# Will this change to a Trainium2 kernel pass its check?

The kernel runs 3 model parts in a row (wan, longf, mobilellm) on the 8 cores of one Trainium2 chip. It is written with Tile and Bass and kept as a source tree under src/, which a build step joins into one file. The check builds it, runs it in the instruction-level simulator with the race detector on, and compares the outputs with a reference. The source before the change passes.

## The change

~~~diff
--- a/src/common/exchange.py
+++ b/src/common/exchange.py
@@ -81,6 +81,27 @@
                 engine.wait_ge(t.line.sent, t.leave)
             engine.clobber_nop([engine.lower_ap(s if _is_ap(s) else s[:]) for s in srcs])
             engine.nop().then_inc(gone, 1)
+    def report(self, arena):
+        nc = self.nc
+        if not hasattr(self, "rep"):
+            self.rep_sent = self.tc.alloc_semaphore("rep_sent", fresh=True)
+            self.rep_n = 0
+            self.rep_dst, self.rep_src = arena["rep_dst"], arena["rep_src"]
+            nc.gpsimd.memset(self.rep_src[:], 0.0)
+        self.rep_n += 1
+        self.rep = [None] + [self.tc.alloc_semaphore(f"rep{q}_{self.rep_n}_recv", fresh=True) for q in range(1, 8)]
+        posted = self.local("posted")
+        with self.tc.tile_critical(done={(posted, 1): [self.rep_dst, self.rep_src]}):
+            for arm in nc.gpsimd.switch_core_id(n=N_ARMS):
+                r = arm.logical % RANKS
+                if r == 0:
+                    for q in (1, 2, 3, 4, 5, 6, 7):
+                        nc.gpsimd.wait_ge(self.rep[q], 1)
+                    nc.gpsimd.sem_inc(self.rep_sent, 1)
+                else:
+                    nc.gpsimd.remote_dma(self.rep_dst[r:r + 1, 8 * self.rep_n - 8:8 * self.rep_n], self.rep_src[0:1, :], remote_sem=self.rep[r], local_sem=self.rep_sent, **self._peer(arm, r, 0, 1))
+            nc.gpsimd.nop().then_inc(posted, 1)
+        self.open["rep"] = Transfer(Line(None, self.rep_sent), 0, self.rep_n, [], [self.rep_src])
     def clear(self, tiles):
         cleared = self.local("cleared")
         with self.tc.tile_critical(done={(cleared, 1): tiles}):
--- a/src/longf/handover.py
+++ b/src/longf/handover.py
@@ -14,7 +14,9 @@
     def table(r):
         g, s = divmod(r, 2)
         return [Send(2 * to + s, dst[:, b:b + n], blocks[:, here:here + n]) for to, b, here, n in pieces(g, 256, 160, FIRST)]
-    return ctx.net.post("l_in", table, [dst], [blocks])
+    t = ctx.net.post("l_in", table, [dst], [blocks])
+    ctx.net.report(ctx.arena)
+    return t
 def receive(ctx, sent):
     nc, x, dst = ctx.nc, ctx.arena["l_x"], ctx.arena["l_in"]
     ctx.net.land(sent, nc.vector)
--- a/src/wan/layer.py
+++ b/src/wan/layer.py
@@ -36,6 +36,7 @@
     yield from proj.heads(ctx, "w_k", lambda k: a["hT"][:, :, k, :], lambda i: vec.col("g_kn", i), lambda i: a["bg"][:, 6 + i:7 + i],
                           lambda i: vec.col("b_k", i), sq, done)
     t = proj.post_key_sums(ctx, "kstat", sq, "kstat", "kstat_in")
+    ctx.net.report(a)
     start.more_vectors(ctx)
     start.source_vectors(ctx)
     fetch_more()
@@ -52,6 +53,7 @@
     yield from proj.values(ctx, "w_v", lambda t, k: a["hT"][:, t, k, :], a["v_own"])
     ctx.v_sent = ctx.net.gather("v", *ctx.v_in, a["v_own"])
     clear_first(ctx)
+    ctx.net.report(a)
     ctx.arrivals = [*ctx.net.forward(ctx.k_sent), *ctx.net.forward(ctx.v_sent)]
     yield
 def queries(ctx):
@@ -104,6 +106,7 @@
                    [(gate, None), (pieces, None)], [(out[0], 1)], [(out[0], 1), (keep, 1)], [(out[0], 1), (keep, 1)], [(out[0], 1), (keep, None)]):
         play((look, 1), *beside, (look, 1))
     play((out[0], None), (query[0], 1))
+    net.report(a)
     net.retire(nc.tensor, "k_near", "k_far", "k_hop", "v_near", "v_far", "v_hop")
     mix2, xb2 = [a.next("mixT") for _ in range(2)], [a.next("x2") for _ in range(2)]
     seek = [cross.attend(ctx, t, cq[t], stat[t], stat_in[t], rc[t], mix2[t]) for t in range(2)]
@@ -116,6 +119,7 @@
          (seek[1], 3), (out2[0], 1), (seek[1], 1), (out2[0], 1), (seek[1], 1), (out2[0], 1), (norm[0], 1), (seek[1], 1), (norm[0], 1),
          (seek[1], None), (out2[1], 1), (norm[0], 2), (out2[1], 1), (norm[0], 1), (out2[1], 1), (norm[0], 1), (out2[1], 1),
          (norm[0], 1))
+    net.report(a)
     up = [ffn.up(ctx, t, h2[t]) for t in range(2)]
     play((up[0], 1), (out2[1], 2), (up[0], 1), (out2[1], 1), (norm[1], 1), (up[0], 1), (norm[1], 3),
          (up[0], 1), (norm[1], None), (up[0], None), (up[1], 1), (ffn.halve(ctx, 0, xb2[0]), None), (prepare, 1),
--- a/src/wan/plan.py
+++ b/src/wan/plan.py
@@ -16,7 +16,7 @@
         Buf("mod_own", (128, 6), F32, s, "w_att", copies=2), Buf("mod_rows", (6, 128), F32, s, "w_att", copies=2),
         Buf("mods_rows", (48, 128), F32, s, "w_att", copies=2), Buf("mods", (128, 72), F32, s, "w_down"),
         Buf("mod_plus", (128, 2, KT), F32, s, "w_up"), Buf("mod_bias", (128, 3, KT), F32, s, "w_down"),
-        *(Buf(f"x_rows{t}", (128, 1536), BF16, s, "w_q") for t in range(2)), Buf("hello", (1, 8), F32, s, "m_out", copies=2), Buf("n_rows", (128, 2, 1536), BF16, s, "w_mod"),
+        *(Buf(f"x_rows{t}", (128, 1536), BF16, s, "w_q") for t in range(2)), Buf("hello", (1, 8), F32, s, "m_out", copies=2), Buf("rep_dst", (8, 64), F32, s, "m_out"), Buf("rep_src", (1, 8), F32, s, "m_out"), Buf("n_rows", (128, 2, 1536), BF16, s, "w_mod"),
         Buf("bn", (128, 2, 3, 6), F32, s, s), Buf("mv", (128, 2, 2), F32, s, s),
         Buf("nT", (128, 2, KT, 128), BF16, s, "w_mod"),
         Buf("memT", (128, KT, MEM), BF16, "w_att", "w_att"),
~~~

## Review

The change adds a report method to the exchange file, five uses of it and two buffers. This read asks how the existing methods in src/common/exchange.py define the ranks, the peers, the semaphores and the open transfers.

~~~text
$ cat -n src/common/exchange.py | sed -n '1,80p'
1	from dataclasses import dataclass
2	from concourse.replica_groups import get_cc_xor_peer_info
3	N_ARMS = 128
4	RANKS = 8
5	@dataclass
6	class Send:
7	    to: int
8	    out: object
9	    src: object
10	    engines: int = 16
11	    def count(self, rank):
12	        return min(self.engines, 16 if (self.to ^ rank) < 4 else 8)
13	@dataclass
14	class Line:
15	    recv: object
16	    sent: object
17	    arrived: int = 0
18	    left: int = 0
19	@dataclass
20	class Transfer:
21	    line: Line
22	    arrive: int
23	    leave: int
24	    dsts: list
25	    srcs: list
26	def _mask(full, n):
27	    bits = [b for b in range(16) if full >> b & 1][:n]
28	    return sum(1 << b for b in bits)
29	class Net:
30	    def __init__(self, tc):
31	        self.tc, self.nc, self.open, self.shared = tc, tc.nc, {}, {}
32	        self.lines, self.turn, self.pairs, self.owed = 0, 0, [[], []], []
33	    def _peer(self, arm, rank, to, n):
34	        p = get_cc_xor_peer_info(arm.logical, rank ^ to, node_id_4=arm.node_id_4)
35	        return dict(pid=p.peer_pid, routing_id=p.peer_routing_id, dma_engine_mask=_mask(p.peer_dma_mask, n))
36	    def local(self, name):
37	        if name not in self.shared:
38	            self.shared[name] = self.tc.alloc_semaphore("net_" + name)
39	        return self.shared[name]
40	    def line(self, name):
41	        self.lines += 1
42	        return Line(*(self.tc.alloc_semaphore(f"{name}{self.lines}_{end}", fresh=True) for end in ("recv", "sent")))
43	    def post(self, name, table, dsts, srcs, after=None, line=None):
44	        nc = self.nc
45	        sends = {r: table(r) for r in range(RANKS)}
46	        arrive = {r: sum(s.count(q) for q in sends for s in sends[q] if s.to == r) for r in range(RANKS)}
47	        leave = {r: sum(s.count(r) for s in sends[r]) for r in range(RANKS)}
48	        line = line or self.line(name)
49	        all_in, all_out = max(arrive.values()), max(leave.values())
50	        line.arrived, line.left = line.arrived + all_in, line.left + all_out
51	        t = Transfer(line, line.arrived, line.left, dsts, srcs)
52	        posted = self.local("posted")
53	        with self.tc.tile_critical(done={(posted, 1): srcs + dsts}):
54	            if after is not None:
55	                nc.gpsimd.wait_ge(after.line.recv, after.arrive)
56	            for arm in nc.gpsimd.switch_core_id(n=N_ARMS):
57	                r = arm.logical % RANKS
58	                for s in sends[r]:
59	                    nc.gpsimd.remote_dma(s.out, s.src, remote_sem=line.recv, local_sem=line.sent, **self._peer(arm, r, s.to, s.count(r)))
60	                for sem, short in ((line.recv, all_in - arrive[r]), (line.sent, all_out - leave[r])):
61	                    if short:
62	                        nc.gpsimd.sem_inc(sem, short)
63	            nc.gpsimd.nop().then_inc(posted, 1)
64	        self.open[name] = t
65	        return t
66	    def land(self, t, engine):
67	        here = self.local(f"here_{engine.engine.name}")
68	        with self.tc.tile_critical(done={(here, 1): t.dsts}):
69	            engine.wait_ge(t.line.recv, t.arrive)
70	            engine.clobber_nop([engine.lower_ap(d if _is_ap(d) else d[:]) for d in t.dsts])
71	            engine.nop().then_inc(here, 1)
72	        t.dsts = []
73	    def owe(self, name):
74	        self.owed.append(name)
75	    def retire(self, engine, *names):
76	        names, self.owed = [*self.owed, *names], []
77	        ts = [self.open.pop(name) for name in names]
78	        srcs, gone = [s for t in ts for s in t.srcs], self.local(f"gone_{engine.engine.name}")
79	        with self.tc.tile_critical(done={(gone, 1): srcs}):
80	            for t in ts:
~~~

Lines 43 to 65 showed that post sends from gpsimd and waits there for a receive if a transfer is given as after (lines 54 and 55); land (line 66) and retire (line 75) wait on the engine passed to them. In report, rank 0 waits on gpsimd itself. What do clear, forward and gather do?

~~~text
$ cat -n src/common/exchange.py | sed -n '80,159p'
80	            for t in ts:
81	                engine.wait_ge(t.line.sent, t.leave)
82	            engine.clobber_nop([engine.lower_ap(s if _is_ap(s) else s[:]) for s in srcs])
83	            engine.nop().then_inc(gone, 1)
84	    def clear(self, tiles):
85	        cleared = self.local("cleared")
86	        with self.tc.tile_critical(done={(cleared, 1): tiles}):
87	            for t in tiles:
88	                last = self.nc.gpsimd.memset(t[:], 0.0)
89	            last.then_inc(cleared, 1)
90	            self.nc.gpsimd.wait_ge(cleared, 1)
91	    def hello(self, arena):
92	        dst, src = arena.next("hello"), arena.next("hello")
93	        self.nc.gpsimd.memset(src[:], 0.0)
94	        return self.swap("hello", dst, src)
95	    def swap(self, name, dst, src, line=None):
96	        return self.post(name, lambda r: [Send(r ^ 1, dst[:], src[:])], [dst], [src], line=line)
97	    def pair_lines(self, n):
98	        mine = self.pairs[self.turn]
99	        self.turn = 1 - self.turn
100	        while len(mine) < n:
101	            mine.append(self.line("pair"))
102	        return mine[:n]
103	    def gather(self, name, near, far, hop, src):
104	        far_t = self.post(name + "_far", lambda r: [Send(r ^ 4, far[:], src[:])], [far], [src])
105	        near_t = self.post(name + "_near", lambda r: [Send(r ^ 2, near[:], src[:])], [near], [src])
106	        return name, far, hop, near_t, far_t
107	    def forward(self, gathered):
108	        name, far, hop, near_t, far_t = gathered
109	        hop_t = self.post(name + "_hop", lambda r: [Send(r ^ 2, hop[:], far[:])], [hop], [far], after=far_t)
110	        return near_t, far_t, hop_t
111	def _is_ap(x):
112	    return hasattr(x, "ap")
~~~

The hazards in view are a gpsimd wait of rank 0 that blocks its own later sends, the count on rep_sent, the fresh semaphores, the bytes of rep_dst and rep_src, and the open entry. Where does src/ use the network methods?

~~~text
$ grep -rnE 'net\.(post|land|retire|owe|clear|gather|forward|report|finish|close|drain|open)|Net\(' src
src/wan/proj.py:42:    ctx.net.land(t, nc.vector)
src/wan/proj.py:44:    ctx.net.owe(name)
src/wan/proj.py:55:    ctx.net.land(t, nc.vector)
src/wan/proj.py:57:    ctx.net.owe(name)
src/wan/output.py:19:    return ctx.net.post("y0", table, [hold[:, :]], [src])
src/wan/layer.py:48:    ctx.k_sent = ctx.net.gather("k", *ctx.k_in, a["k_own"])
src/wan/layer.py:53:    ctx.v_sent = ctx.net.gather("v", *ctx.v_in, a["v_own"])
src/wan/layer.py:55:    ctx.arrivals = [*ctx.net.forward(ctx.k_sent), *ctx.net.forward(ctx.v_sent)]
src/wan/layer.py:79:    ctx.net.owe("source")
src/wan/layer.py:93:        net.land(t, nc.tensor)
src/wan/layer.py:102:        net.land(t, nc.tensor)
src/wan/layer.py:107:    net.retire(nc.tensor, "k_near", "k_far", "k_hop", "v_near", "v_far", "v_hop")
src/wan/source.py:54:    return ctx.net.post("source", table, [ck, cv, sums], [a["ck_part"], a["cv_part"], a["ck_sum"]])
src/wan/source.py:57:    ctx.net.land(sent, nc.vector)
src/wan/mod.py:33:    ctx.mod_sent = n, dst, ctx.net.post(f"mod{n}", lambda r: [Send(q, dst[n * r:n * r + n, :], rows[0:n], 8) for q in range(RANKS)], [dst], [rows])
src/wan/mod.py:37:    ctx.net.land(t, engine)
src/wan/mod.py:44:    ctx.net.owe(f"mod{n}")
src/mobilellm/handover.py:15:    return ctx.net.post("m_in", table, [dst], [blocks])
src/mobilellm/handover.py:19:    ctx.net.land(sent, nc.scalar)
src/mobilellm/handover.py:44:    return ctx.net.post("m_rows", table, [dst], [src])
src/mobilellm/layer.py:15:    ctx.net.clear(ctx.m_kv_in)
src/mobilellm/layer.py:25:    ctx.m_rows_sent.append(ctx.net.post(f"y2{c}", table, [hold], [y]))
src/mobilellm/layer.py:31:    ctx.m_share_sent = ctx.net.post("y2share", table, [both], [share])
src/mobilellm/layer.py:34:    ctx.net.land(ctx.m_share_sent, nc.vector)
src/mobilellm/layer.py:37:        ctx.net.land(t, ctx.nc.sync)
src/mobilellm/layer.py:44:    net.land(ctx.m_sent, nc.tensor)
src/mobilellm/layer.py:45:    net.retire(nc.tensor, "m_in", "m_rows")
src/mobilellm/layer.py:47:    net.retire(nc.tensor, "m_kv")
src/mobilellm/layer.py:48:    net.land(rows_sent, nc.vector)
src/mobilellm/qkv.py:46:    ctx.m_sent = ctx.net.post("m_kv", table, list(ctx.m_kv_in), [kv])
src/schedule.py:29:    ctx.net, ctx.tables = Net(tc), Tables(nc)
src/schedule.py:48:                ctx.net.land(t, nc.sync)
src/schedule.py:52:    ctx.net.retire(nc.sync, *list(ctx.net.open))
src/common/residual.py:9:        net.land(t, ctx.nc.vector)
src/common/residual.py:18:            net.retire(ctx.nc.vector, *(f"{name}.{i}" for i in range(chunks)))
src/longf/handover.py:17:    return ctx.net.post("l_in", table, [dst], [blocks])
src/longf/handover.py:20:    ctx.net.land(sent, nc.vector)
src/longf/output.py:17:    return ctx.net.post("y1", table, [hold[:, :]], [rows])
src/longf/layer.py:18:    net.land(ctx.halo_k, nc.tensor)
src/longf/layer.py:22:    net.land(ctx.halo_v, nc.tensor)
(45 lines in all)
~~~

The lines of clear showed a wait on gpsimd, and the grep showed src/schedule.py line 52 retiring every remaining open entry on sync. This read asks how src/schedule.py runs the layers, and when the run ends.

~~~text
$ cat -n src/schedule.py | sed -n '1,60p'
1	from src.common import consts
2	from src.common.arena import Arena, Banks
3	from src.common.context import Ctx
4	from src.common.exchange import Net
5	from src.common.order import chain
6	from src.common.rank0 import store
7	from src.common.stream import Stream, ring_bufs
8	from src.common.tables import Tables
9	from src.common.types import BF16
10	from src.longf import handover as longf_handover
11	from src.longf import layer as longf
12	from src.longf import output as longf_output
13	from src.longf import plan as longf_plan
14	from src.longf import qkv as longf_qkv
15	from src.longf import start as longf_start
16	from src.mobilellm import handover as mobilellm_handover
17	from src.mobilellm import layer as mobilellm
18	from src.mobilellm import plan as mobilellm_plan
19	from src.mobilellm import start as mobilellm_start
20	from src.wan import layer as wan
21	from src.wan import output as wan_output
22	from src.wan import plan as wan_plan
23	from src.wan import start as wan_start
24	def run(tc, ins, outs, sbuf, psum):
25	    nc = tc.nc
26	    stages = wan_plan.STAGES + longf_plan.STAGES + mobilellm_plan.STAGES
27	    arena = Arena(sbuf, [*ring_bufs(stages, "w_cross"), *consts.bufs(stages), *wan_plan.bufs(), *longf_plan.bufs(stages[0]), *mobilellm_plan.bufs(stages[0])], stages)
28	    ctx = Ctx(nc, tc, ins, outs, arena, Banks(psum))
29	    ctx.net, ctx.tables = Net(tc), Tables(nc)
30	    holds = [nc.dram_tensor(f"y{i}_hold", shape, BF16) for i, shape in enumerate(([1024, 1536], [640, 768]))]
31	    with tc.manual_schedule():
32	        wan_start.tokens(ctx)
33	        ctx.rank = nc.partition_id()
34	        ctx.stream = Stream(tc, arena, wan_plan.loads(ins, ctx.rank) + longf_plan.loads(ins) + mobilellm_plan.loads(ins), "w_up.4")
35	        ctx.consts = consts.Consts(ctx)
36	        handed = []
37	        rest = wan.run(ctx, lambda c: (longf_qkv.halo_buffers(c), mobilellm.clear_first(c)), lambda: (longf_start.fetches(ctx), mobilellm_start.fetches(ctx)),
38	                chain(longf.prepare(ctx), mobilellm.prepare(ctx)), lambda: handed.append(longf_handover.send(ctx)))
39	        mobilellm.clear_shares(ctx)
40	        longf.run(ctx, handed[0], chain(rest, wan_output.rows(ctx)), lambda: handed.append(mobilellm_handover.send_columns(ctx)))
41	        longf_output.rows(ctx)
42	        rows = mobilellm_handover.send_rows(ctx)
43	        h = mobilellm_handover.columns(ctx, handed[1])
44	        held = wan_output.send(ctx, holds[0]), longf_output.send(ctx, holds[1])
45	        def stores():
46	            ctx.stream.ahead(99)
47	            for i, t in enumerate(held):
48	                ctx.net.land(t, nc.sync)
49	                store(ctx, outs[i][:, :], holds[i][:, :])
50	        mobilellm.run(ctx, h, rows, stores)
51	        mobilellm.store_rows(ctx)
52	    ctx.net.retire(nc.sync, *list(ctx.net.open))
~~~

The retire in src/wan/layer.py stands at line 107. This read asks what is emitted after the third and fourth report sites.

~~~text
$ cat -n src/wan/layer.py | sed -n '80,145p'
80	    yield
81	def run(ctx, clear_first, fetch_more, prepare, half_done):
82	    a, net, nc = ctx.arena, ctx.net, ctx.nc
83	    ctx.k_in, ctx.v_in, ctx.sums = [a.next("k_in") for _ in range(3)], [a.next("v_in") for _ in range(3)], {}
84	    res = [a.next("x0h") for _ in range(2)]
85	    begin(ctx)
86	    k, v, small = keys(ctx, fetch_more), values(ctx, clear_first), after_keys(ctx, res)
87	    play((k, 1), (small, 1), (k, HEADS + 1), (small, 1), (v, 2), (k, None), (v, None), (small, 1), (queries(ctx), None), (small, None))
88	    ctx.stream.hold(net, ctx.arrivals[-1])
89	    ctx.vecs["wan"].turn(TURN)
90	    proj.query_scale(ctx, "q", ctx.q_sums, a["qstat"], a["qstat_in"], a["rq"])
91	    own, pieces, gate, keep = mod.own_part(ctx, ["w_mod_b.0", "w_mod_b.1"]), source_positions(ctx), before_out(ctx), source_norm(ctx)
92	    for t in ctx.arrivals[:3]:
93	        net.land(t, nc.tensor)
94	    k_tiles = [a["k_own"], *ctx.k_in]
95	    v_rows = [v[:, t, :] for v in (a["v_own"], *ctx.v_in) for t in range(2)]
96	    mix, xb, cq, stat, stat_in, rc = ([a.next(n) for _ in range(2)] for n in ("mixT", "x1", "cqT", "cstat", "cstat_in", "rc"))
97	    look = attention.attend(ctx, k_tiles, v_rows, mix)
98	    out = [reduce.attention_out(ctx, t, (0, 1), "w_o", mix[t], xb[t], "in_o", half_res=res[t], scale=2, bias_row=0) for t in range(2)]
99	    query = [cross.queries(ctx, t, xb[t], cq[t], stat[t], stat_in[t]) for t in range(2)]
100	    play((look, 6))
101	    for t in ctx.arrivals[3:]:
102	        net.land(t, nc.tensor)
103	    for beside in ([], [(own, 2)], [(own, None), (pieces, 1)], [(pieces, 1)], [(pieces, 2)], [(pieces, 3)], [(pieces, 2)], [(gate, 1), (pieces, 1)],
104	                   [(gate, None), (pieces, None)], [(out[0], 1)], [(out[0], 1), (keep, 1)], [(out[0], 1), (keep, 1)], [(out[0], 1), (keep, None)]):
105	        play((look, 1), *beside, (look, 1))
106	    play((out[0], None), (query[0], 1))
107	    net.retire(nc.tensor, "k_near", "k_far", "k_hop", "v_near", "v_far", "v_hop")
108	    mix2, xb2 = [a.next("mixT") for _ in range(2)], [a.next("x2") for _ in range(2)]
109	    seek = [cross.attend(ctx, t, cq[t], stat[t], stat_in[t], rc[t], mix2[t]) for t in range(2)]
110	    out2 = [reduce.attention_out(ctx, t, (0, 1), "w_co", mix2[t], xb2[t], "in_co", res=xb[t], bias_row=2) for t in range(2)]
111	    h2 = [a.next("h2T") for _ in range(2)]
112	    norm = [ffn.norm(ctx, xb2[t], h2[t]) for t in range(2)]
113	    play((query[0], 1), (out[1], 1), (query[0], 2), (out[1], 1), (query[0], 1), (out[1], 1), (seek[0], 1), (out[1], 1), (seek[0], 3),
114	         (out[1], 1), (seek[0], 1), (out[1], 1), (seek[0], 1), (out[1], 1), (query[1], 1), (seek[0], 1), (query[1], 2), (seek[0], None),
115	         (out2[0], 1), (query[1], 1), (out2[0], 1), (query[1], 1), (out2[0], 1), (seek[1], 1), (out2[0], 1),
116	         (seek[1], 3), (out2[0], 1), (seek[1], 1), (out2[0], 1), (seek[1], 1), (out2[0], 1), (norm[0], 1), (seek[1], 1), (norm[0], 1),
117	         (seek[1], None), (out2[1], 1), (norm[0], 2), (out2[1], 1), (norm[0], 1), (out2[1], 1), (norm[0], 1), (out2[1], 1),
118	         (norm[0], 1))
119	    up = [ffn.up(ctx, t, h2[t]) for t in range(2)]
120	    play((up[0], 1), (out2[1], 2), (up[0], 1), (out2[1], 1), (norm[1], 1), (up[0], 1), (norm[1], 3),
121	         (up[0], 1), (norm[1], None), (up[0], None), (up[1], 1), (ffn.halve(ctx, 0, xb2[0]), None), (prepare, 1),
122	         (up[1], 1), (ffn.halve(ctx, 1, xb2[1]), None), (prepare, None), (up[1], None))
123	    down = ffn.down(ctx, half_done)
124	    play((down, 6))
125	    return down
~~~

src/schedule.py showed retire of all open entries after the last stage, and the diff shows hello with the lifetime the new buffers get. Line 2 of src/schedule.py imports the arena from src/common/arena.py. How does it place buffers, and does the subscript used in report allocate a tile or only look one up?

~~~text
$ cat -n src/common/arena.py | sed -n '1,80p'
1	from dataclasses import dataclass
2	from concourse import mybir
3	BANK = 2048
4	LIMIT = 212_800
5	@dataclass(frozen=True)
6	class Buf:
7	    name: str
8	    shape: tuple
9	    dtype: object
10	    first: str
11	    last: str
12	    copies: int = 1
13	    @property
14	    def slot_bytes(self):
15	        n = 1
16	        for d in self.shape[1:]:
17	            n *= d
18	        return -(-n * mybir.dt.size(self.dtype) // 32) * 32
19	    @property
20	    def bytes(self):
21	        return self.slot_bytes * self.copies
22	def place(bufs, stages):
23	    at = {s: i for i, s in enumerate(stages)}
24	    span = {b.name: (at[b.first], at[b.last]) for b in bufs}
25	    long = lambda b: 1 + span[b.name][1] - span[b.name][0]
26	    for key in (lambda b: -b.bytes * long(b), lambda b: -b.bytes * long(b) ** 2, lambda b: -b.bytes * long(b) ** 0.5,
27	                lambda b: (-long(b), -b.bytes), lambda b: -b.bytes, lambda b: (span[b.name][0], -b.bytes)):
28	        placed, lost = _lowest(sorted(bufs, key=key), span)
29	        if not lost:
30	            return placed
31	    raise AssertionError(f"SBUF plan: no room for {lost}")
32	def _lowest(bufs, span):
33	    placed = {}
34	    for b in bufs:
35	        lo, hi = span[b.name]
36	        assert lo <= hi, b.name
37	        taken = sorted((placed[o.name], placed[o.name] + o.bytes) for o in bufs
38	                       if o.name in placed and span[o.name][0] <= hi and lo <= span[o.name][1])
39	        off = 0
40	        for a, z in taken:
41	            if off + b.bytes <= a:
42	                break
43	            off = max(off, z)
44	        if off + b.bytes > LIMIT:
45	            return placed, b.name
46	        placed[b.name] = off
47	    return placed, None
48	class Arena:
49	    def __init__(self, pool, bufs, stages):
50	        self.pool, self.bufs = pool, {b.name: b for b in bufs}
51	        assert len(self.bufs) == len(bufs), "two buffers of one name"
52	        self.offsets, self.made, self.turn = place(bufs, stages), {}, {}
53	    def __getitem__(self, name):
54	        if name not in self.made:
55	            self.made[name] = self.next(name)
56	        return self.made[name]
57	    def next(self, name):
58	        b = self.bufs[name]
59	        turn = self.turn[name] = self.turn.get(name, -1) + 1
60	        off = self.offsets[name] + b.slot_bytes * (turn % b.copies)
61	        return self.pool.tile(list(b.shape), b.dtype, name=f"{name}_{turn}", offset=off)
62	class Banks:
63	    def __init__(self, pool):
64	        self.pool, self.turn, self.count = pool, {}, 0
65	    def take(self, ring, shape, dtype):
66	        turn = self.turn[ring] = self.turn.get(ring, -1) + 1
67	        self.count += 1
68	        bank = ring[turn % len(ring)]
69	        return self.pool.tile(list(shape), dtype, name=f"ps{self.count}", offset=bank * BANK)
~~~

src/common/arena.py lines 53 to 56 allocate a tile once and reuse it, and lines 37 to 46 keep live spans apart. The report sends with a mask of one engine and counts one arrival. Where is remote_dma defined?

~~~text
$ grep -rnE 'def remote_dma\(|def switch_core_id|poison set|def tile_critical|def manual_schedule|def sem_inc|def wait_ge' lib/concourse
(library or docs, not printed)
~~~

One of the hits was lib/concourse/tile.py line 1108, the remote_dma of a collective block, which calls nc.gpsimd.remote_dma. What does it add to the semaphores with a mask of one engine?

~~~text
$ cat -n lib/concourse/tile.py | sed -n '1100,1175p'
(library or docs, not printed)
~~~

These lines state no count for remote_dma; in src/common/exchange.py lines 11, 12, 46 and 59, post counts on as many arrivals as it asks engines of the mask. The five reports take 35 fresh ids and rep_sent. Which other lines of src/ take a line, a swap or a fetch semaphore?

~~~text
$ grep -rnE '\.swap\(|\.line\(|pair_lines|\.post\(|\.gather\(|fetch\(|SLOTS|MORE|post_key_sums|row_sums\(|line=|\.forward\(|hello\(' src
src/wan/proj.py:34:def post_key_sums(ctx, name, sq, stat, stat_in):
src/wan/proj.py:39:    return ctx.net.swap(name, a[stat_in], a[stat])
src/wan/proj.py:46:def row_sums(ctx, ring, name, sq, stat, stat_in, tokens):
src/wan/proj.py:52:    return ctx.net.swap(name, stat_in, stat)
src/wan/cross.py:35:    ctx.sums[t] = ctx.net.swap(f"cq{t}", stat_in, stat)
src/wan/output.py:19:    return ctx.net.post("y0", table, [hold[:, :]], [src])
src/wan/layer.py:9:    hello = ctx.net.hello(ctx.arena)
src/wan/layer.py:38:    t = proj.post_key_sums(ctx, "kstat", sq, "kstat", "kstat_in")
src/wan/layer.py:48:    ctx.k_sent = ctx.net.gather("k", *ctx.k_in, a["k_own"])
src/wan/layer.py:53:    ctx.v_sent = ctx.net.gather("v", *ctx.v_in, a["v_own"])
src/wan/layer.py:55:    ctx.arrivals = [*ctx.net.forward(ctx.k_sent), *ctx.net.forward(ctx.v_sent)]
src/wan/layer.py:64:    ctx.q_sums = proj.row_sums(ctx, TURN, "q", sq, a["qstat"], a["qstat_in"], [slice(0, 128), slice(128, 256)])
src/wan/start.py:10:        fetch(ctx, ctx.nc.scalar, f"x{t}", [(x[:], ctx.ins["wan_x"][128 * t:128 * t + 128, :])], [x])
src/wan/start.py:13:    fetch(ctx, nc.scalar, "cond", [(a["cond_rows"][:], ins["wan_cond"].rearrange("o (t p) -> (o t) p", p=128))], [a["cond_rows"]])
src/wan/start.py:18:    fetch(ctx, ctx.nc.scalar, "cs", [(a["cs_rows"][:, i], ctx.ins[n].rearrange("(t p) e -> p t e", p=128)) for i, n in enumerate(("wan_cos", "wan_sin"))], [a["cs_rows"]])
src/wan/source.py:54:    return ctx.net.post("source", table, [ck, cv, sums], [a["ck_part"], a["cv_part"], a["ck_sum"]])
src/wan/mod.py:33:    ctx.mod_sent = n, dst, ctx.net.post(f"mod{n}", lambda r: [Send(q, dst[n * r:n * r + n, :], rows[0:n], 8) for q in range(RANKS)], [dst], [rows])
src/mobilellm/handover.py:15:    return ctx.net.post("m_in", table, [dst], [blocks])
src/mobilellm/handover.py:44:    return ctx.net.post("m_rows", table, [dst], [src])
src/mobilellm/layer.py:25:    ctx.m_rows_sent.append(ctx.net.post(f"y2{c}", table, [hold], [y]))
src/mobilellm/layer.py:31:    ctx.m_share_sent = ctx.net.post("y2share", table, [both], [share])
src/mobilellm/start.py:10:    fetch(ctx, nc.sync, "m_cs", [(a["m_cs"][:, i, :], ins["mobilellm_" + n][:, :]) for i, n in enumerate(("cos", "sin"))], [a["m_cs"]])
src/mobilellm/start.py:17:    fetch(ctx, nc.sync, "m_edge", [(edge[:], src[bass.ds(ctx.rank, 1), :, :].rearrange("o p c -> (o p) c"))], [edge])
src/mobilellm/qkv.py:46:    ctx.m_sent = ctx.net.post("m_kv", table, list(ctx.m_kv_in), [kv])
src/common/stream.py:4:SLOTS, MORE = 10, 3
src/common/stream.py:6:    return [Buf("ring", (128, SLOT), BF16, stages[0], stages[-1], copies=SLOTS), Buf("ring_more", (128, SLOT), BF16, more_from, stages[-1], copies=MORE)]
src/common/stream.py:19:        self.sems = [tc.alloc_semaphore(f"ring{i}") for i in range(SLOTS + MORE)]
src/common/stream.py:24:            joined = at >= 0 and at % (SLOTS + MORE) < MORE
src/common/stream.py:25:            self.order.append(SLOTS + at % (SLOTS + MORE) if joined else turn % SLOTS)
src/common/stream.py:30:            slot = self.arena.next("ring" if place < SLOTS else "ring_more")
src/common/consts.py:25:        fetch(ctx, nc.scalar, "tables", [(self.stage[:], nc.inline_tensor(table, name="pair_tables")[:, :, :])], [self.stage])
src/common/vectors.py:18:        fetch(ctx, engine, prefix + "vec", pairs, [self.rows])
src/common/exchange.py:43:    def post(self, name, table, dsts, srcs, after=None, line=None):
src/common/exchange.py:48:        line = line or self.line(name)
src/common/exchange.py:91:    def hello(self, arena):
src/common/exchange.py:94:        return self.swap("hello", dst, src)
src/common/exchange.py:95:    def swap(self, name, dst, src, line=None):
src/common/exchange.py:96:        return self.post(name, lambda r: [Send(r ^ 1, dst[:], src[:])], [dst], [src], line=line)
src/common/exchange.py:97:    def pair_lines(self, n):
src/common/exchange.py:101:            mine.append(self.line("pair"))
(52 lines in all)
~~~

The src/ list ended before its last 12 lines. The first grep showed src/common/residual.py landing and retiring chunked transfers. On how many lines does it send them?

~~~text
$ cat -n src/common/residual.py | sed -n '1,40p'
1	def share_and_add(ctx, name, part_buf, recv_buf, chunks, product, finish, add, lag=3):
2	    net, lines, sent, late = ctx.net, ctx.net.pair_lines(chunks), [], None
3	    def send(c, ps):
4	        part, recv = ctx.arena.next(part_buf), ctx.arena.next(recv_buf)
5	        finish(c, part, ps)
6	        sent.append((part, recv, net.swap(f"{name}.{c}", recv, part, lines[c])))
7	    def join(c):
8	        part, recv, t = sent[c]
9	        net.land(t, ctx.nc.vector)
10	        add(c, part, recv)
11	    for c in range(chunks + 1 + lag):
12	        if late is not None:
13	            send(c - 1, late)
14	        late = product(c) if c < chunks else None
15	        if c > lag:
16	            join(c - lag - 1)
17	        if c == chunks + lag:
18	            net.retire(ctx.nc.vector, *(f"{name}.{i}" for i in range(chunks)))
19	        yield
~~~

residual.py lines 2 and 6 showed one pair line per chunk; pair_lines (src/common/exchange.py lines 97 to 102) hands the same lines out again at a later turn. Which lib lines state a number for the semaphore ids that a kernel can take?

~~~text
$ grep -rnE 'MAX_SEMS *=|ROUTE_SEMS *=|[Ss]emaphore.*\b(1[0-9][0-9]|2[0-5][0-9])\b|\b(1[0-9][0-9]|2[0-5][0-9])\b.*semaphore|H2H_MAX_SEMAPHORES' lib/concourse
(library or docs, not printed)
~~~

A comment in lib/concourse/kernels/custom_comms/ring_config.py, on the budget of one h2h collective, mentions a range of about 100 ids; whether it binds this kernel is open. There remains the order of the fifth report, which src/schedule.py line 38 passes as half_done into src/wan/ffn.py. Where in the down phase does it stand?

~~~text
$ cat -n src/wan/ffn.py | sed -n '38,80p'
38	    nc, vec, hid = ctx.nc, ctx.vecs["wan"], ctx.arena["hid"]
39	    for c in range(6):
40	        n, units = min(384, FF_OWN - 384 * c), []
41	        w = ctx.stream.get(f"w_up.{c}", shape=(12, n))
42	        for m in range(3 * c, 3 * c + 3):
43	            at, size, bank = 128 * (m % 3), min(128, FF_OWN - 128 * m), ctx.banks.take(UP, (128, 128), F32)
44	            keep = lambda m=m, size=size, bank=bank: nc.scalar.activation(
45	                hid[:size, m, 128 * t:128 * t + 128], bank[:size], ACT.Gelu_apprx_tanh, bias=vec.col("b_up", m)[:size])
46	            units.append((bank, bank[:size], [(w[:, k, at:at + size], h[:, k, :]) for k in range(KT)], keep))
47	        ctx.tables.use(GELU)
48	        filled_and_kept(ctx, "up", units, dict(pe=[ctx.stream.slots[f"w_up.{c}"], h], act=[vec.cols]), [hid])
49	        yield
50	def halve(ctx, t, xb):
51	    ctx.nc.scalar.mul(ctx.arena["x2h"][:, t], xb[:], 0.5)
52	    yield
53	def down(ctx, half_done):
54	    nc, a, hid, out, bias = ctx.nc, ctx.arena, ctx.arena["hid"], ctx.arena["x3T"], ctx.arena["mod_bias"]
55	    def product(c):
56	        slot = f"w_down.{c}"
57	        w, last = ctx.stream.get(slot, shape=(17, 256)), ctx.stream.get(slot, 17 * 256, 64, (256,))
58	        ps = ctx.banks.take(ACC, (128, 2, T), F32)
59	        for j in range(2):
60	            at = 128 * j
61	            accumulate(nc, ps[:, j, :], [(w[:, k, at:at + 128], hid[:, k, :]) for k in range(UP_TILES - 1)]
62	                       + [(last[:, at:at + 128], hid[0:64, UP_TILES - 1, :])])
63	        return ps
64	    def finish(c, part, ps):
65	        for j in range(2):
66	            m = 2 * c + j
67	            nc.scalar.activation(_pair(part)[:, j, :], ps[:, j, :], ACT.Identity, bias=bias[:, 1, m:m + 1], scale=mod(ctx, 5, m))
68	        halves = _pair(part).rearrange("p m (h t) -> p h m t", h=2)
69	        nc.vector.tensor_add(halves, halves, a["x2h"][:, :, 2 * c:2 * c + 2, :])
70	    def add(c, part, got):
71	        nc.vector.tensor_add(out[:, 2 * c:2 * c + 2, :], _pair(part), _pair(got))
72	        if c < 3:
73	            nc.vector.tensor_copy(a["x3b"][:, :, 2 * c:2 * c + 2, :], out[:, 2 * c:2 * c + 2, :].rearrange("p m (b t) -> p b m t", t=32))
74	        if c == 2:
75	            half_done()
76	    yield from share_and_add(ctx, "w_down", "part", "in_down", 6, product, finish, add, lag=1)
77	def _pair(part):
78	    return part[:].rearrange("p a b -> p (a b)").rearrange("p (m t) -> p m t", m=2)
~~~

src/wan/ffn.py lines 74 to 76 showed the fifth report after chunk 2 joins, at one place of the program that every core follows. The pool of ids and the room in SBUF are still open.

## Verdict

1. The change adds five reports: ranks 1 to 7 each send 32 bytes to rank 0, whose gpsimd waits for all seven. Previously post waited on gpsimd for a receive only where a transfer was given as after (exchange.py lines 54 and 55).
2. Deadlock: each report's sends and waits stand at one program point for all cores. Rank 0 has traced its earlier sends by then, and the landings and the wait on after that were read follow their posts. No peer likely needs a later send of rank 0, so the stall ends. The order within manual_schedule was not read.
3. Receive counts: every report and peer has a fresh semaphore, raised once by a one-engine send (post counts in the same way, exchange.py lines 46 and 59), so a wait for 1 has one source.
4. rep_sent: each core gains one per report, five in all. The open entry is replaced each time, and schedule.py line 52 retires it with count 5, which needs all five increments.
5. Bytes: rows r and columns 8n-8 to 8n are disjoint, and five reports end at column 40 of 64. arena.py lines 37 to 46 keep live spans apart; both buffers get the lifetime of hello, from s to m_out. rep_src is written once, before the sends.
6. Open: 36 more semaphore ids, whose pool size was not settled (ring_config.py speaks of about 100), and 288 more bytes under LIMIT. The ids weigh most; the existing kernel already seems to need more than 100, so the pool is likely larger and the kernel likely passes.

Forecast: passes.

## The check

~~~text
tile_stack_wan_longf_mobilellm.py: 49 modules, 2011 lines
Relative error of output 0 in the simulator: 4.532e-03
Relative error of output 1 in the simulator: 6.809e-03
Relative error of output 2 in the simulator: 7.194e-03
1 passed
~~~

## What the pass rests on

The check passed with all three outputs, so the ids and the room in SBUF sufficed. The choice under test is the fresh semaphore for each peer and each report. Does one semaphore, counted to 7 times the number of the report, let sends of a later report meet an earlier wait?

Each report takes seven fresh semaphores, so rank 0 counts one arrival from a known peer for a known report. src/wan/layer.py places the second report after the k and v gathers, which post without an after wait, and forward, with its wait, comes later. A peer can therefore likely send report 2 before rank 0 has seen all of report 1. With one shared semaphore, the wait for 7 can be met by six sends of report 1 and one of report 2, so the race detector should find that different increments can meet it.

~~~diff
--- a/src/common/exchange.py
+++ b/src/common/exchange.py
@@ -89,14 +89,15 @@
             self.rep_dst, self.rep_src = arena["rep_dst"], arena["rep_src"]
             nc.gpsimd.memset(self.rep_src[:], 0.0)
         self.rep_n += 1
-        self.rep = [None] + [self.tc.alloc_semaphore(f"rep{q}_{self.rep_n}_recv", fresh=True) for q in range(1, 8)]
+        if self.rep_n == 1:
+            self.rep = [self.tc.alloc_semaphore("rep_recv", fresh=True)] * 8
         posted = self.local("posted")
         with self.tc.tile_critical(done={(posted, 1): [self.rep_dst, self.rep_src]}):
             for arm in nc.gpsimd.switch_core_id(n=N_ARMS):
                 r = arm.logical % RANKS
                 if r == 0:
                     for q in (1, 2, 3, 4, 5, 6, 7):
-                        nc.gpsimd.wait_ge(self.rep[q], 1)
+                        nc.gpsimd.wait_ge(self.rep[q], 7 * self.rep_n)
                     nc.gpsimd.sem_inc(self.rep_sent, 1)
                 else:
                     nc.gpsimd.remote_dma(self.rep_dst[r:r + 1, 8 * self.rep_n - 8:8 * self.rep_n], self.rep_src[0:1, :], remote_sem=self.rep[r], local_sem=self.rep_sent, **self._peer(arm, r, 0, 1))
~~~

The build should succeed and the simulator should stop with SemaphoreRace on rep_recv at rank 0's gpsimd wait, worker 1, likely at the first report's wait for 7, which a send of the second report can also meet.

~~~text
tile_stack_wan_longf_mobilellm.py: 49 modules, 2012 lines
E   concourse.bass_interp.WorkerRaceCondition: Worker process crashed during simulation: 1 (exit code 1)
E   Worker 1 raised bass_rust.SemaphoreRace: core 7 (I-3787) increments semaphore 131:rep_recv from 7 to 8 and is ordered neither after Pool (I-2200)'s wait for it >= 7 nor after core 7 (I-2190) (incremented it to 1), core 4 (I-2192) (incremented it to 2), core 6 (I-2188) (incremented it to 3), core 1 (I-2205) (incremented it to 4), core 2 (I-2207) (incremented it to 5), core 5 (I-2194) (incremented it to 6), core 3 (I-2209) (incremented it to 7), which that wait counted: on hardware it may land first and be what that wait saw instead.
1 failed
~~~

## Why

In src/common/exchange.py, report allocates a fresh semaphore for each of the seven peers at every report, and rank 0's gpsimd waits for 1 on each, so a later report raises other semaphores. The changed kernel passed. With one shared rep_recv and a wait for 7 times the report's number, worker 1 raised SemaphoreRace: core 7's increment from 7 to 8 was ordered neither after the Pool wait for 7 nor after the increments which that wait had counted. That edit merged peers and reports at once, so the runs do not isolate whether separate peers were needed too.

In these runs, one count shared by all peers and reports failed where a later increment was ordered neither after an earlier wait nor after the increments it counted, while a fresh semaphore per peer and report held.

Read before the verdict: src/common/exchange.py:1-80, src/common/exchange.py:80-159, src/schedule.py:1-60, src/wan/layer.py:80-145, src/common/arena.py:1-80, lib/concourse/tile.py:1100-1175, src/common/residual.py:1-40, src/wan/ffn.py:38-80.
